# Will this change to a Trainium2 kernel pass its check?

The kernel runs 3 model parts in a row (stable3, qwenmoe, mobilellm) on the 8 cores of one Trainium2 chip. It is written with Tile and Bass and kept as a source tree under src/, which a build step joins into one file. The check builds it, runs it in the instruction-level simulator with the race detector on, and compares the outputs with a reference. The source before the change passes.

## The change

~~~diff
--- a/src/common/exchange.py
+++ b/src/common/exchange.py
@@ -14,7 +14,7 @@
 class Exchange:
     def __init__(self, cx, stack, routes):
         self.cx, self.routes = cx, {r.name: (i, r) for i, r in enumerate(routes)}
-        self.dests, self.arrivals = {r.name: cx.arena.sb(r.name) for r in routes}, {}
+        self.dests = {r.name: cx.arena.sb(r.name) for r in routes}
         self.handle = stack.enter_context(
             cx.tc.collective(replica_groups=GROUPS, shared_outs=[d[:] for d in self.dests.values()], sems=len(routes))
         )
@@ -22,7 +22,7 @@
         i, route = self.routes[name]
         dest, sem = self.dests[name], self.handle.sems[i]
         n = self.handle.remote_dma_broadcast_einops(dest[:], source, remote_sem=sem, **WORDS[route.kind])
-        self.arrivals[name] = self.handle.wait_inc(sem, n, acquire=[dest[:]], block_collective=route.alone)
+        self.handle.wait_inc(sem, n, acquire=[dest[:]], block_collective=route.alone)
         self.cx.stream.advance()
         return dest
 def fold_rows(cx, name, slots, mine, banks, spans, first=True):
--- a/src/common/stream.py
+++ b/src/common/stream.py
@@ -5,7 +5,7 @@
 WINDOW = 2_400_000
 class Load:
     def __init__(self, name, inner, pieces):
-        self.name, self.inner, self.pieces, self.hold = name, tuple(inner), list(pieces), None
+        self.name, self.inner, self.pieces = name, tuple(inner), list(pieces)
     def bytes_of(self, count):
         n = 2 * count
         for d in self.inner:
@@ -30,8 +30,6 @@
         while self.next < len(self.order):
             load, i = self.order[self.next]
             if i == 0:
-                if load.hold and load.hold not in self.cx.exchange.arrivals:
-                    return
                 start = self.head if self.head + load.bytes <= RING else 0
                 if not self.fits(start, load.bytes):
                     return
@@ -46,8 +44,6 @@
         tile = cx.arena.ring(f"{load.name}_{i}", (count, *load.inner), BF, at, parts)
         with cx.tc.tile_critical(done={(sem, 16): [tile]}, name=f"load {load.name} {i}") as section:
             cx.nc.sync.dma_start(out=tile[:], in_=source(cx.ins)).then_inc(sem, 16)
-        if load.hold and i == 0:
-            after(cx, section, cx.exchange.arrivals[load.hold], "a core ahead of the others leaves them HBM's bandwidth")
         under_way = 0
         for earlier, size in reversed(self.started):
             if under_way >= WINDOW:
--- a/src/qwenmoe/config.py
+++ b/src/qwenmoe/config.py
@@ -7,6 +7,7 @@
 STARTS = [0, 128, 256]
 NEXT_T, NEXT = 48, 1152
 A = NEXT // 128
+SPLIT = 1280
 ALL, PAIR = ("core_a", "core_b", "hbm"), ("core_a", "core_b")
 SPEC = {
     "qwenmoe_w_gate": (PAIR, None, "hbm"),
--- a/src/qwenmoe/down.py
+++ b/src/qwenmoe/down.py
@@ -1,12 +1,12 @@
 from src.common.lines import pump
 from src.common.matmul import accumulate
-from src.qwenmoe.config import A, EXPERTS, NEXT_T, ROWS
+from src.qwenmoe.config import A, EXPERTS, NEXT_T, ROWS, SPLIT
 STEPS = [(e, c) for e in range(EXPERTS) for c in range(3)]
-PLACES = {"a": [("q.y0", 0, 5), ("q.y1", 5, 4)], "b": [("q.y2", 9, 4), ("q.y3", 13, 3)]}
+PLACES = {"a": [("q.y0", 0, 5), ("q.y1", 5, 5)], "b": [("q.y2", 10, 3), ("q.y3", 13, 3)]}
 def _matmuls(cx, part, banks, step, i):
     e, c = step
     _, first, n = PLACES[part][i]
-    column, rows = (0 if part == "a" else 128 * A), ROWS[c]
+    column, rows = (0 if part == "a" else SPLIT), ROWS[c]
     w, x = cx.stream.at(f"q.down{part}{e}", c)[:rows], cx.q_hid[e][:rows, c]
     return [
         (banks[i][:, j - first], w[:, 128 * j - column : 128 * (j + 1) - column], x, step == STEPS[0] and j == first, step == STEPS[-1])
@@ -34,10 +34,11 @@
     cx.x2_part, cx.q_part = cx.arena.sb("x2.part"), cx.arena.sb("q.part")
     view = cx.x2_part[:].rearrange("p j (s h t) -> p h j s t", h=2, t=12)
     def copies(bank, first, n):
-        tokens = bank[:, :, :NEXT_T].rearrange("p j (s t) -> p j s t", s=4)
-        yield [(cx.x2_part, view[:, h, first : first + n], tokens) for h in range(2)]
+        some = min(n, A - first)
+        tokens = bank[:, :some, :NEXT_T].rearrange("p j (s t) -> p j s t", s=4)
+        yield [(cx.x2_part, view[:, h, first : first + some], tokens) for h in range(2)]
         yield [(cx.q_part, cx.q_part[:, first : first + n], bank[:])]
-    _down(cx, "a", cx.q_abanks, STEPS[9:], copies, warm="warm7", every=9)
+    _down(cx, "a", cx.q_abanks, STEPS[9:], copies, warm="warm7", every=10)
 def down_b(cx, e):
     if e == 0:
         cx.q_banks = [cx.arena.ps(name) for name, _, _ in PLACES["b"]]
--- a/src/qwenmoe/plan.py
+++ b/src/qwenmoe/plan.py
@@ -2,7 +2,7 @@
 from src.common.exchange import Route
 from src.common.folds import G
 from src.common.stream import Load, pieces
-from src.qwenmoe.config import A, D, EXPERTS, F, HALF, J, NEXT, ROUTED, STARTS, T
+from src.qwenmoe.config import A, D, EXPERTS, F, HALF, J, NEXT, ROUTED, SPLIT, STARTS, T
 BUFFERS = [
     Buf("q.gates", (ROUTED,), BF, "setup", "prepare", T),
     Buf("q.g", (J,), BF, "setup", "q.norm"),
@@ -32,15 +32,15 @@
     Bank("q.stats", 3, (T,)),
     *[Bank(f"q.gu{b}", b, (3, T)) for b in range(3)],
     Bank("q.y0", 4, (5, T)),
-    Bank("q.y1", 5, (4, T)),
-    Bank("q.y2", 6, (4, T)),
+    Bank("q.y1", 5, (5, T)),
+    Bank("q.y2", 6, (3, T)),
     Bank("q.y3", 7, (3, T)),
     *[Bank(f"x2.rows{b}", b, (3, 128), BF, T) for b in (2, 3, 0)],
     Bank("x2.sum", 0, (A, 12)),
     Bank("y1.sum", 6, (J * T // G,), F32, 16 * G),
     *[Bank(f"q.out{b}", b, (4, 128), BF, T) for b in (6, 7, 3, 0)],
 ]
-PARTS = {"a": (0, NEXT), "b": (NEXT, D)}
+PARTS = {"a": (0, SPLIT), "b": (SPLIT, D)}
 def gate_up_loads(experts):
     for e in experts:
         for name in ("gate", "up"):
--- a/src/schedule.py
+++ b/src/schedule.py
@@ -46,13 +46,9 @@
     yield from s_plan.down_loads("c")
     yield from m_plan.mlp_loads()
 assert {s_config.EPS, q_config.EPS, m_config.EPS} == {consts.EPS}
-HOLDS = {"m.vals": "x2"}
 def start_stream(cx):
     cx.x1_slots, cx.x1 = {}, {}
-    order = list(loads())
-    for load in order:
-        load.hold = HOLDS.get(load.name)
-    cx.stream = Stream(cx, order)
+    cx.stream = Stream(cx, loads())
 def open_exchange(cx):
     cx.exchange = Exchange(cx, cx.stack, ROUTES)
 ROUTES = [*s_plan.ROUTES, *q_plan.ROUTES, *m_plan.ROUTES]
~~~

## Review

The diff removes the hold in src/common/stream.py that kept a load back until an exchange arrival, and moves the split of the down weights from 1152 to 1280 columns. From the whole stream file: how are ring slots placed, freed and ordered, and which semaphore does each load use?

~~~text
$ cat -n src/common/stream.py | sed -n '1,80p'
1	from src.common.arena import RING
2	from src.common.base import BF
3	from src.common.order import after
4	SEMS = 8
5	WINDOW = 2_400_000
6	class Load:
7	    def __init__(self, name, inner, pieces):
8	        self.name, self.inner, self.pieces, self.hold = name, tuple(inner), list(pieces), None
9	    def bytes_of(self, count):
10	        n = 2 * count
11	        for d in self.inner:
12	            n *= d
13	        return -(-n // 32) * 32
14	    @property
15	    def bytes(self):
16	        return sum(self.bytes_of(count) for count, _, _ in self.pieces)
17	def pieces(rows, steps, source):
18	    for lo, hi in zip(steps, steps[1:]):
19	        yield hi - lo, rows, lambda ins, lo=lo, hi=hi: source(ins)[:, lo:hi]
20	class Stream:
21	    def __init__(self, cx, loads):
22	        self.cx, self.tiles = cx, {}
23	        self.order = [(load, i) for load in loads for i in range(len(load.pieces))]
24	        self.sems = [cx.tc.alloc_semaphore(f"stream{i}") for i in range(SEMS)]
25	        self.next, self.live, self.head, self.started = 0, [], 0, []
26	        self.advance()
27	    def fits(self, start, size):
28	        return all(start + size <= a or b <= start for a, b, _ in self.live)
29	    def advance(self):
30	        while self.next < len(self.order):
31	            load, i = self.order[self.next]
32	            if i == 0:
33	                if load.hold and load.hold not in self.cx.exchange.arrivals:
34	                    return
35	                start = self.head if self.head + load.bytes <= RING else 0
36	                if not self.fits(start, load.bytes):
37	                    return
38	                self.live.append((start, start + load.bytes, load.name))
39	                self.head, self.tiles[load.name], load.at = start + load.bytes, [], start
40	            self.tiles[load.name].append(self.start(load, i))
41	            self.next += 1
42	    def start(self, load, i):
43	        cx, sem = self.cx, self.sems[len(self.started) % SEMS]
44	        count, parts, source = load.pieces[i]
45	        at, load.at = load.at, load.at + load.bytes_of(count)
46	        tile = cx.arena.ring(f"{load.name}_{i}", (count, *load.inner), BF, at, parts)
47	        with cx.tc.tile_critical(done={(sem, 16): [tile]}, name=f"load {load.name} {i}") as section:
48	            cx.nc.sync.dma_start(out=tile[:], in_=source(cx.ins)).then_inc(sem, 16)
49	        if load.hold and i == 0:
50	            after(cx, section, cx.exchange.arrivals[load.hold], "a core ahead of the others leaves them HBM's bandwidth")
51	        under_way = 0
52	        for earlier, size in reversed(self.started):
53	            if under_way >= WINDOW:
54	                after(cx, section, earlier, "at most WINDOW bytes under way")
55	                break
56	            under_way += size
57	        self.started.append((section, parts * load.bytes_of(count)))
58	        return tile, count
59	    def all(self, *names):
60	        for name in names:
61	            self.check(name)
62	        return [tile for name in names for tile, _ in self.tiles[name]]
63	    def at(self, name, index):
64	        self.check(name)
65	        for tile, count in self.tiles[name]:
66	            if index < count:
67	                return tile[:, index]
68	            index -= count
69	        raise IndexError(name)
70	    def check(self, name):
71	        whole = not any(load.name == name for load, _ in self.order[self.next :])
72	        assert name in self.tiles and whole, f"{name} is not loaded yet; live: {[n for _, _, n in self.live]}"
73	    def retire(self, *names):
74	        for name in names:
75	            del self.tiles[name]
76	        self.live = [x for x in self.live if x[2] not in names]
77	        self.advance()
~~~

Lines 27 to 58 show a ring of RING bytes placed at build time, eight semaphores taken in turn at line 43, and line 54 ordering a load after an earlier one once WINDOW bytes are under way; the hold was set on named loads, and the return at line 34 kept back the loads behind them too. From the diff's plan hunk: which pieces do the two down parts have, and which buffers and banks lie beside them?

~~~text
$ cat -n src/qwenmoe/plan.py | sed -n '1,80p'
1	from src.common.base import BF, F32, Bank, Buf
2	from src.common.exchange import Route
3	from src.common.folds import G
4	from src.common.stream import Load, pieces
5	from src.qwenmoe.config import A, D, EXPERTS, F, HALF, J, NEXT, ROUTED, STARTS, T
6	BUFFERS = [
7	    Buf("q.gates", (ROUTED,), BF, "setup", "prepare", T),
8	    Buf("q.g", (J,), BF, "setup", "q.norm"),
9	    Buf("q.gatesB", (ROUTED, T), F32, "prepare", "q.factors"),
10	    *[Buf(f"q.xg{p}", (HALF, T), BF, "q.norma", "q.gateup") for p in "ab"],
11	    *[Buf(f"q.sq{p}", (HALF, T), BF, "q.norma", "q.factors") for p in "ab"],
12	    *[Buf(f"q.sums{p}", (HALF // 2, T), BF, "q.norma", "q.factors") for p in "ab"],
13	    Buf("q.r", (EXPERTS, T), F32, "q.factors", "q.gateup"),
14	    Buf("q.tmp0", (3, T), F32, "q.gateup", "q.gateup"),
15	    Buf("q.tmp1", (3, T), F32, "q.gateup", "q.gateup"),
16	    *[Buf(f"q.hid{e}", (3, T), BF, "q.norma", "q.downb") for e in range(EXPERTS)],
17	    Buf("q.pick", (12,), BF, "prepare", "x2.take", T),
18	    Buf("x2.part", (A, T), BF, "q.downa", "x2"),
19	    Buf("x2.rows", (NEXT,), BF, "x2", "x2.take", T),
20	    Buf("q.part", (J, T), BF, "q.downa", "y1.sum"),
21	    Buf("y1.mine", (J * T // G,), BF, "y1.sum", "y1.rows", 16 * G),
22	    Buf("q.y", (D,), BF, "y1.rows", "end", T),
23	]
24	ROUTES = [
25	    Route("x2", "scatter rows", (NEXT,), alone=True, parts=T),
26	    Route("y1.slots", "scatter rows", (J * T,)),
27	    Route("y1", "gather spread", (J * T,)),
28	]
29	BANKS = [
30	    Bank("q.gatesB", 6, (ROUTED, T)),
31	    *[Bank(f"q.xT{b}", b, (4, T), BF) for b in (4, 5, 6, 7)],
32	    Bank("q.stats", 3, (T,)),
33	    *[Bank(f"q.gu{b}", b, (3, T)) for b in range(3)],
34	    Bank("q.y0", 4, (5, T)),
35	    Bank("q.y1", 5, (4, T)),
36	    Bank("q.y2", 6, (4, T)),
37	    Bank("q.y3", 7, (3, T)),
38	    *[Bank(f"x2.rows{b}", b, (3, 128), BF, T) for b in (2, 3, 0)],
39	    Bank("x2.sum", 0, (A, 12)),
40	    Bank("y1.sum", 6, (J * T // G,), F32, 16 * G),
41	    *[Bank(f"q.out{b}", b, (4, 128), BF, T) for b in (6, 7, 3, 0)],
42	]
43	PARTS = {"a": (0, NEXT), "b": (NEXT, D)}
44	def gate_up_loads(experts):
45	    for e in experts:
46	        for name in ("gate", "up"):
47	            def half(ins, h, name=name, e=e):
48	                w = ins[f"qwenmoe_w_{name}"][e] if e < ROUTED else ins[f"qwenmoe_w_s{name[0]}"][:, :]
49	                return w.rearrange("(h p j) f -> h p j f", h=2, j=HALF)[h]
50	            yield Load(f"q.{name}{e}", (F,), [
51	                piece for h in range(2) for piece in pieces(128, [0, HALF], lambda ins, half=half, h=h: half(ins, h))
52	            ])
53	def down_loads(part, experts):
54	    lo, hi = PARTS[part]
55	    for e in experts:
56	        def rows(ins, e=e):
57	            w = ins["qwenmoe_w_down"][e] if e < ROUTED else ins["qwenmoe_w_sd"][:, :]
58	            return w[:, lo:hi]
59	        yield Load(f"q.down{part}{e}", (hi - lo,), [
60	            *pieces(128, [0, 1, 2], lambda ins, rows=rows: rows(ins)[: STARTS[2]].rearrange("(c p) d -> p c d", p=128)),
61	            (1, 96, lambda ins, rows=rows: rows(ins)[STARTS[2] :].unsqueeze(1)),
62	        ])
~~~

The stream file also showed that check at lines 70 to 72 asserts that a load has been started before use. From the down hunk: which code issues the matmuls of q.y0 to q.y3, which buffers take the copies, and when are the down parts retired from the ring?

~~~text
$ cat -n src/qwenmoe/down.py | sed -n '1,75p'
1	from src.common.lines import pump
2	from src.common.matmul import accumulate
3	from src.qwenmoe.config import A, EXPERTS, NEXT_T, ROWS
4	STEPS = [(e, c) for e in range(EXPERTS) for c in range(3)]
5	PLACES = {"a": [("q.y0", 0, 5), ("q.y1", 5, 4)], "b": [("q.y2", 9, 4), ("q.y3", 13, 3)]}
6	def _matmuls(cx, part, banks, step, i):
7	    e, c = step
8	    _, first, n = PLACES[part][i]
9	    column, rows = (0 if part == "a" else 128 * A), ROWS[c]
10	    w, x = cx.stream.at(f"q.down{part}{e}", c)[:rows], cx.q_hid[e][:rows, c]
11	    return [
12	        (banks[i][:, j - first], w[:, 128 * j - column : 128 * (j + 1) - column], x, step == STEPS[0] and j == first, step == STEPS[-1])
13	        for j in range(first, first + n)
14	    ]
15	def _down(cx, part, banks, steps, copies, **warm):
16	    experts = sorted({e for e, _ in steps})
17	    early = [m for step in steps[:-1] for i in range(2) for m in _matmuls(cx, part, banks, step, i)]
18	    groups = [
19	        ((early if i == 0 else []) + _matmuls(cx, part, banks, steps[-1], i), bank, copies(bank, first, n))
20	        for i, (bank, (_, first, n)) in enumerate(zip(banks, PLACES[part]))
21	    ]
22	    loads = [f"q.down{part}{e}" for e in experts]
23	    pump(cx, f"expert down {part}", groups, [*cx.stream.all(*loads), *(cx.q_hid[e] for e in experts)], **warm)
24	    cx.stream.retire(*loads)
25	def open_a(cx):
26	    cx.q_abanks = [cx.arena.ps(name) for name, _, _ in PLACES["a"]]
27	def block_a(cx, e):
28	    for step in STEPS[3 * e : 3 * e + 3]:
29	        for i in range(2):
30	            for out, w, x, start, stop in _matmuls(cx, "a", cx.q_abanks, step, i):
31	                last = cx.nc.tensor.matmul(out, w, x, start=start, stop=stop, skip_group_check=True)
32	    return last
33	def down_a(cx):
34	    cx.x2_part, cx.q_part = cx.arena.sb("x2.part"), cx.arena.sb("q.part")
35	    view = cx.x2_part[:].rearrange("p j (s h t) -> p h j s t", h=2, t=12)
36	    def copies(bank, first, n):
37	        tokens = bank[:, :, :NEXT_T].rearrange("p j (s t) -> p j s t", s=4)
38	        yield [(cx.x2_part, view[:, h, first : first + n], tokens) for h in range(2)]
39	        yield [(cx.q_part, cx.q_part[:, first : first + n], bank[:])]
40	    _down(cx, "a", cx.q_abanks, STEPS[9:], copies, warm="warm7", every=9)
41	def down_b(cx, e):
42	    if e == 0:
43	        cx.q_banks = [cx.arena.ps(name) for name, _, _ in PLACES["b"]]
44	    accumulate(cx, [m for step in STEPS[3 * e : 3 * e + 3] for i in range(2) for m in _matmuls(cx, "b", cx.q_banks, step, i)])
45	    cx.stream.retire(f"q.downb{e}")
46	def finish_b(cx):
47	    _down(cx, "b", cx.q_banks, STEPS[9:], lambda bank, first, n: [[(cx.q_part, cx.q_part[:, first : first + n], bank[:])]])
~~~

The results gave the pieces of parts a and b (three per expert) and the matmuls; with the change part a has ten blocks of 128 columns, five in each bank. From down.py line 27: who calls block_a, down_a, down_b and finish_b, where is pump, and who uses the names arrivals and NEXT?

~~~text
$ grep -rnE 'block_a|open_a|down_a|down_b|finish_b|def pump|def accumulate|def after|arrivals|\bNEXT\b|RING|\bPARTS\b|q_abanks|every\b' src
src/qwenmoe/down.py:25:def open_a(cx):
src/qwenmoe/down.py:26:    cx.q_abanks = [cx.arena.ps(name) for name, _, _ in PLACES["a"]]
src/qwenmoe/down.py:27:def block_a(cx, e):
src/qwenmoe/down.py:30:            for out, w, x, start, stop in _matmuls(cx, "a", cx.q_abanks, step, i):
src/qwenmoe/down.py:33:def down_a(cx):
src/qwenmoe/down.py:40:    _down(cx, "a", cx.q_abanks, STEPS[9:], copies, warm="warm7", every=9)
src/qwenmoe/down.py:41:def down_b(cx, e):
src/qwenmoe/down.py:46:def finish_b(cx):
src/qwenmoe/gateup.py:4:from src.qwenmoe.down import block_a, open_a
src/qwenmoe/gateup.py:27:    open_a(cx)
src/qwenmoe/gateup.py:52:                s.pe.mark(block_a(cx, e))
src/qwenmoe/gateup.py:54:        s.uses(s.pe, [*banks, *cx.q_xg.values(), *cx.q_abanks])
src/qwenmoe/config.py:8:NEXT_T, NEXT = 48, 1152
src/qwenmoe/config.py:9:A = NEXT // 128
src/qwenmoe/plan.py:5:from src.qwenmoe.config import A, D, EXPERTS, F, HALF, J, NEXT, ROUTED, STARTS, T
src/qwenmoe/plan.py:19:    Buf("x2.rows", (NEXT,), BF, "x2", "x2.take", T),
src/qwenmoe/plan.py:25:    Route("x2", "scatter rows", (NEXT,), alone=True, parts=T),
src/qwenmoe/plan.py:43:PARTS = {"a": (0, NEXT), "b": (NEXT, D)}
src/qwenmoe/plan.py:54:    lo, hi = PARTS[part]
src/stable3/config.py:8:PARTS = {"a": (0, 1024), "b": (1024, 2048), "c": (2048, 2560)}
src/stable3/output.py:4:from src.stable3.config import PARTS
src/stable3/output.py:12:    nc, a, slots, lo = cx.nc, cx.arena, cx.x1_slots[part], PARTS[part][0]
src/stable3/output.py:31:        lo, hi = PARTS[part]
src/stable3/plan.py:5:from src.stable3.config import CHUNKS, D, DOWN_STEPS, F, FULL, K, LOADS, PARTS, REST, T
src/stable3/plan.py:19:    *[Buf(f"s.part{p}", (hi - lo,), BF, f"s.down{p}", f"x1{p}", T) for p, (lo, hi) in PARTS.items()],
src/stable3/plan.py:24:    *[Route(f"x1{p}.slots", "scatter rows", (hi - lo,), parts=T) for p, (lo, hi) in PARTS.items()],
src/stable3/plan.py:46:    left, right = PARTS[part]
src/schedule.py:75:    ("q.downa", q_down.down_a),
src/schedule.py:88:    ("q.downb", *(partial(q_down.down_b, e=e) for e in range(3)), q_down.finish_b),
src/common/arena.py:2:RING = 132 * 1024
src/common/arena.py:19:        options = [(rest(s, b.bytes, lo, hi), s) for s in starts if RING + s + b.bytes <= TOTAL]
src/common/arena.py:39:        return self.sbuf.tile([b.parts, *b.shape], b.dtype, offset=RING + self.where[name], name=self.tag(name))
src/common/lines.py:28:def pump(cx, name, groups, reads, warm=None, every=0):
src/common/lines.py:33:                if every and count % every == 0:
src/common/stream.py:1:from src.common.arena import RING
src/common/stream.py:33:                if load.hold and load.hold not in self.cx.exchange.arrivals:
src/common/stream.py:35:                start = self.head if self.head + load.bytes <= RING else 0
src/common/stream.py:50:            after(cx, section, cx.exchange.arrivals[load.hold], "a core ahead of the others leaves them HBM's bandwidth")
src/common/order.py:4:def after(cx, later, earlier, why):
src/common/matmul.py:1:def accumulate(cx, jobs):
(42 lines in all)
~~~

The grep named gateup.py line 52 as the caller of block_a, with a mark on what it returns, its last matmul. From there: which down parts does block_a read there, and are marks counted in a way that the larger part changes?

~~~text
$ cat -n src/qwenmoe/gateup.py | sed -n '1,70p'
1	from src.common import glu
2	from src.common.lines import Section
3	from src.qwenmoe.config import EXPERTS, HALF, J, ROUTED, ROWS, STARTS
4	from src.qwenmoe.down import block_a, open_a
5	SPANS = ((slice(0, 2), ROWS[0]), (slice(2, 3), ROWS[2]))
6	def _name(t):
7	    return f"q.{'up' if t % 2 else 'gate'}{t // 2}"
8	def _product(cx, t, bank, part):
9	    first = HALF * "ab".index(part)
10	    for j in range(first, first + HALF):
11	        w = cx.stream.at(_name(t), j)
12	        for c, rows in enumerate(ROWS):
13	            last = cx.nc.tensor.matmul(
14	                bank[:rows, c], w[:, STARTS[c] : STARTS[c] + rows], cx.q_xg[part][:, j - first],
15	                start=j == 0 and c == 0, stop=j == J - 1, skip_group_check=True,
16	            )
17	    return last
18	def first_halves(cx):
19	    a = cx.arena
20	    cx.q_hid, cx.q_gu = [a.sb(f"q.hid{e}") for e in range(EXPERTS)], [a.ps(f"q.gu{b}") for b in range(3)]
21	    for t in range(3):
22	        _product(cx, t, cx.q_gu[t], "a")
23	def second_half(cx):
24	    _product(cx, 0, cx.q_gu[0], "b")
25	def pipeline(cx):
26	    nc, a = cx.nc, cx.arena
27	    open_a(cx)
28	    banks, tmps = cx.q_gu, [a.sb("q.tmp0"), a.sb("q.tmp1")]
29	    made, read = {0: None}, {}
30	    def view(t):
31	        return lambda span, rows: banks[t % 3][:rows, span]
32	    with Section(cx, "experts") as s:
33	        def product(t):
34	            if t - 3 in read:
35	                s.dve.wait(nc.tensor, read[t - 3])
36	            for part in "ab" if t > 2 else "b":
37	                last = _product(cx, t, banks[t % 3], part)
38	            made[t] = s.pe.mark(last)
39	            tiles = cx.stream.all(_name(t))
40	            s.uses(s.pe, tiles if t > 2 else tiles[len(tiles) // 2 :])
41	        product(1)
42	        for e in range(EXPERTS):
43	            tmp = tmps[e % 2]
44	            read[2 * e] = glu.shape(cx, s, SPANS, view(2 * e), tmp, cx.q_r[:, ROUTED], made[2 * e])
45	            if e + 1 < EXPERTS:
46	                product(2 * e + 2)
47	            read[2 * e + 1] = glu.finish(cx, s, SPANS, view(2 * e + 1), tmp, cx.q_r[:, e], cx.q_hid[e], made[2 * e + 1])
48	            s.uses(s.dve, [cx.q_hid[e]])
49	            if e + 1 < EXPERTS:
50	                product(2 * e + 3)
51	                s.dve.wait(nc.tensor, read[2 * e + 1])
52	                s.pe.mark(block_a(cx, e))
53	                s.uses(s.pe, [*cx.stream.all(f"q.downa{e}"), cx.q_hid[e]])
54	        s.uses(s.pe, [*banks, *cx.q_xg.values(), *cx.q_abanks])
55	        s.uses(s.act, tmps)
56	        s.uses(s.dve, [*banks, *tmps, cx.q_r])
57	    cx.stream.retire(*(_name(t) for t in range(2 * EXPERTS)), *(f"q.downa{e}" for e in range(EXPERTS - 1)))
~~~

The grep also placed pump at lines.py line 28 with every at line 33. From down.py line 40, which now passes ten: how does pump interleave matmuls, copies and warm work, and which semaphores and counts does it hold?

~~~text
$ cat -n src/common/lines.py | sed -n '1,80p'
1	class Line:
2	    def __init__(self, sem):
3	        self.sem, self.count = sem, 0
4	    def mark(self, ins):
5	        ins.then_inc(self.sem, 1)
6	        self.count += 1
7	        return self.count
8	    def wait(self, engine, value):
9	        engine.wait_ge(self.sem, value)
10	class Section:
11	    def __init__(self, cx, name, warm=None):
12	        self.cx, self.name, self.done, self.warm = cx, name, {}, warm and cx.arena.ps(warm)
13	        if not hasattr(cx, "line_sems"):
14	            cx.line_sems = {n: cx.tc.alloc_semaphore(f"line_{n}") for n in ("pe", "act", "dve")}
15	    def __enter__(self):
16	        self.pe, self.act, self.dve = (Line(self.cx.line_sems[n]) for n in ("pe", "act", "dve"))
17	        self.guard = self.cx.tc.tile_critical(done=self.done, name=self.name)
18	        self.guard.__enter__()
19	        return self
20	    def uses(self, line, tiles):
21	        self.done.setdefault((line.sem, line.count), []).extend(tiles)
22	    def beat(self, columns=256):
23	        self.cx.nc.tensor.matmul(self.warm[:, :columns], self.cx.eye[:], self.cx.dull[:, :columns], start=True, stop=True)
24	    def __exit__(self, *error):
25	        if self.warm is not None:
26	            self.uses(self.pe, [self.warm, self.cx.eye, self.cx.dull])
27	        return self.guard.__exit__(*error)
28	def pump(cx, name, groups, reads, warm=None, every=0):
29	    nc, count = cx.nc, 0
30	    with Section(cx, name, warm) as s:
31	        for i, (matmuls, bank, copies) in enumerate(groups):
32	            for dst, w, x, start, stop in matmuls:
33	                if every and count % every == 0:
34	                    s.beat()
35	                count += 1
36	                last = nc.tensor.matmul(dst, w, x, start=start, stop=stop, skip_group_check=True)
37	            value = s.pe.mark(last)
38	            on_act = (len(groups) - i) % 2
39	            engine, line = (nc.scalar, s.act) if on_act else (nc.vector, s.dve)
40	            copy = nc.scalar.copy if on_act else nc.vector.tensor_copy
41	            s.pe.wait(engine, value)
42	            for some in copies:
43	                for _, out, view in some:
44	                    ins = copy(out, view)
45	                line.mark(ins)
46	                s.uses(line, [tile for tile, _, _ in some])
47	            s.uses(line, [bank])
48	        s.uses(s.pe, reads)
~~~

The grep placed the calls of down_a and down_b in schedule.py at lines 75 and 88, where the diff also removes HOLDS. From there: in which order are loads listed and stages run?

~~~text
$ cat -n src/schedule.py | sed -n '22,101p'
22	from src.stable3 import config as s_config
23	from src.stable3 import gateup as s_gateup
24	from src.stable3 import norm as s_norm
25	from src.stable3 import output as s_output
26	from src.stable3 import plan as s_plan
27	class Context:
28	    def __init__(self, tc, ins, outs):
29	        self.tc, self.nc, self.ins, self.outs = tc, tc.nc, ins, outs
30	def loads():
31	    gate_up, down = q_plan.gate_up_loads, q_plan.down_loads
32	    yield from s_plan.gate_up_loads()
33	    yield from s_plan.down_loads("a")
34	    yield from s_plan.down_loads("b")
35	    yield from gate_up([0, 1])
36	    yield from down("a", [0])
37	    yield from gate_up([2])
38	    yield from down("a", [1])
39	    yield from gate_up([3])
40	    yield from down("a", [2, 3])
41	    yield from m_plan.key_loads()
42	    yield from m_plan.qkv_loads()
43	    yield from m_plan.value_loads()
44	    yield from m_plan.out_loads()
45	    yield from down("b", range(4))
46	    yield from s_plan.down_loads("c")
47	    yield from m_plan.mlp_loads()
48	assert {s_config.EPS, q_config.EPS, m_config.EPS} == {consts.EPS}
49	HOLDS = {"m.vals": "x2"}
50	def start_stream(cx):
51	    cx.x1_slots, cx.x1 = {}, {}
52	    order = list(loads())
53	    for load in order:
54	        load.hold = HOLDS.get(load.name)
55	    cx.stream = Stream(cx, order)
56	def open_exchange(cx):
57	    cx.exchange = Exchange(cx, cx.stack, ROUTES)
58	ROUTES = [*s_plan.ROUTES, *q_plan.ROUTES, *m_plan.ROUTES]
59	BUFFERS = [*consts.BUFFERS, *s_plan.BUFFERS, *q_plan.BUFFERS, *m_plan.BUFFERS, *(r.buffer() for r in ROUTES)]
60	BANKS = [*consts.BANKS, *s_plan.BANKS, *q_plan.BANKS, *m_plan.BANKS]
61	SCHEDULE = (
62	    ("setup", s_norm.load, tables.log_exp, open_exchange, consts.setup, start_stream, q_norm.load, m_prepare.load),
63	    ("s.norm", partial(warm, count=80), s_norm.norm, tables.silu, consts.identify, s_norm.pick),
64	    ("s.gateup", s_gateup.gateup, tables.log_exp),
65	    ("s.downa", partial(s_output.send, part="a")),
66	    ("s.downb", partial(s_output.send, part="b")),
67	    ("x1a", partial(s_output.share, part="a")),
68	    ("x1b", partial(s_output.share, part="b")),
69	    ("prepare", q_norm.prepare, m_prepare.angles, m_prepare.rope_matrix, m_prepare.picks, consts.spreads, m_output.pick,
70	     s_output.pick_spread, s_output.keep_warm),
71	    ("q.norma", partial(q_norm.norm, part="a"), partial(q_norm.add_squares, part="a"), q_gateup.first_halves),
72	    ("q.norm", partial(q_norm.norm, part="b"), q_gateup.second_half, partial(q_norm.add_squares, part="b")),
73	    ("q.factors", q_norm.factors, tables.silu),
74	    ("q.gateup", q_gateup.pipeline, tables.log_exp),
75	    ("q.downa", q_down.down_a),
76	    ("x2", q_output.share),
77	    ("m.keys", m_prepare.start_keys, m_prepare.keys),
78	    ("x2.take", q_output.take),
79	    ("m.qkv", m_qkv.tokens, m_qkv.project),
80	    ("m.rotate", m_qkv.rotate),
81	    ("m.newvals", m_qkv.new_values),
82	    ("m.scores", m_attend.scores),
83	    ("m.softmax", m_attend.softmax_rows),
84	    ("m.weights", m_attend.weights),
85	    ("m.values", m_attend.values),
86	    ("m.oproj", m_oproj.oproj),
87	    ("x3", m_oproj.share),
88	    ("q.downb", *(partial(q_down.down_b, e=e) for e in range(3)), q_down.finish_b),
89	    ("y1", q_output.send_rest),
90	    ("s.downc", partial(s_output.send, part="c")),
91	    ("x3.take", m_oproj.take),
92	    ("m.mlp", m_mlp.norm, tables.silu),
93	    ("m.gateup", m_mlp.gateup),
94	    ("y1.sum", q_output.sum_rest),
95	    ("m.down", m_mlp.down),
96	    ("m.out", m_output.share, partial(s_output.store, parts="ab")),
97	    ("x1c", s_output.share_c),
98	    ("m.sum", m_output.total),
99	    ("y1.rows", q_output.rows, partial(s_output.store, parts="c"), m_output.store),
100	    ("end",),
101	)
~~~

The schedule gave the load order; gateup.py line 57 retires eight gate and up loads and downa0 to 2 together, and pump shows the copies on two lines, untouched in count. Open hazards: ring fit and the line 72 assertion, reuse of eight semaphores, sync queue order, early m.vals. From stream.py line 73: which lines retire, and how are the other stable3 and qwen loads cut?

~~~text
$ grep -rnE 'retire\(|Load\(|pieces\(|def .*loads|^(PARTS|STEPS|DOWN_STEPS|LOADS|REST|FULL|CHUNKS|K|D|T|F|J|HALF|EXPERTS|ROUTED|[A-Z], [A-Z]).* = .*[0-9]|nc\.sync' src
src/qwenmoe/down.py:4:STEPS = [(e, c) for e in range(EXPERTS) for c in range(3)]
src/qwenmoe/down.py:24:    cx.stream.retire(*loads)
src/qwenmoe/down.py:45:    cx.stream.retire(f"q.downb{e}")
src/qwenmoe/gateup.py:57:    cx.stream.retire(*(_name(t) for t in range(2 * EXPERTS)), *(f"q.downa{e}" for e in range(EXPERTS - 1)))
src/qwenmoe/config.py:1:T, D, EPS = 96, 2048, 1e-06
src/qwenmoe/config.py:2:J = D // 128
src/qwenmoe/config.py:3:HALF = J // 2
src/qwenmoe/config.py:4:ROUTED, F = 3, 704 // 2
src/qwenmoe/config.py:5:EXPERTS = ROUTED + 1
src/qwenmoe/output.py:34:    cx.nc.sync.dma_start(out=cx.outs[1][:, :], in_=y[:])
src/qwenmoe/plan.py:43:PARTS = {"a": (0, NEXT), "b": (NEXT, D)}
src/qwenmoe/plan.py:44:def gate_up_loads(experts):
src/qwenmoe/plan.py:50:            yield Load(f"q.{name}{e}", (F,), [
src/qwenmoe/plan.py:51:                piece for h in range(2) for piece in pieces(128, [0, HALF], lambda ins, half=half, h=h: half(ins, h))
src/qwenmoe/plan.py:53:def down_loads(part, experts):
src/qwenmoe/plan.py:59:        yield Load(f"q.down{part}{e}", (hi - lo,), [
src/qwenmoe/plan.py:60:            *pieces(128, [0, 1, 2], lambda ins, rows=rows: rows(ins)[: STARTS[2]].rearrange("(c p) d -> p c d", p=128)),
src/stable3/down.py:16:    cx.stream.retire(name)
src/stable3/gateup.py:28:    cx.stream.retire(*(f"s.{name}{lo}" for lo, *_ in LOADS for name in ("gate", "up")))
src/stable3/norm.py:13:        nc.sync.dma_start(out=cx.s_x[name][:], in_=cx.ins["stable3_x"][:, lo:hi])
src/stable3/config.py:1:T, D, EPS = 96, 2560, 1e-06
src/stable3/config.py:2:K = D // 128
src/stable3/config.py:3:F = 6912 // 8
src/stable3/config.py:4:FULL, REST = divmod(F, 128)
src/stable3/config.py:5:CHUNKS = FULL + 1
src/stable3/config.py:7:LOADS = [[0, 4], [4, 12], [12, 16, 20]]
src/stable3/config.py:8:PARTS = {"a": (0, 1024), "b": (1024, 2048), "c": (2048, 2560)}
src/stable3/config.py:9:DOWN_STEPS = [0, 2, 4, 5, 6]
src/stable3/output.py:32:        cx.nc.sync.dma_start(out=cx.outs[0][:, lo:hi], in_=cx.x1[part][:])
src/stable3/plan.py:39:def gate_up_loads():
src/stable3/plan.py:44:            yield Load(f"s.{name}{steps[0]}", (F,), pieces(128, steps, source))
src/stable3/plan.py:45:def down_loads(part):
src/stable3/plan.py:51:    yield Load(f"s.down{part}", (right - left,), [*pieces(128, DOWN_STEPS, full), (1, REST, last)])
src/mobilellm/config.py:1:T, D, EPS = 48, 1152, 1e-06
src/mobilellm/config.py:2:J = D // 128
src/mobilellm/config.py:4:B, KV, G, E, S = 12, 3, 3, 64, 192
src/mobilellm/output.py:13:    cx.nc.sync.dma_start(out=cx.outs[2][:, :], in_=cx.y2[:])
src/mobilellm/mlp.py:34:    cx.stream.retire("m.gate", "m.up")
src/mobilellm/mlp.py:46:    cx.stream.retire("m.down")
src/mobilellm/plan.py:80:    yield from pieces(128, steps, lambda ins: ins[f"mobilellm_{name}"][:1024].rearrange("(p j) f -> p j f", j=HEAD))
(67 lines in all)
~~~

The grep gave the stable3 and qwen sizes and several retire lines, but cut off the rest of its list; the last line printed is mobilellm/plan.py line 80. Still open: whether the ring holds these loads at the stage that asserts them. How are the key, qkv, value, out and mlp loads cut?

~~~text
$ cat -n src/mobilellm/plan.py | sed -n '52,125p'
52	BANKS = [
53	    Bank("m.kT1", 1, (SLOTS, 128), BF),
54	    Bank("m.kT2", 2, (SLOTS, 128), BF),
55	    Bank("m.stats", 3, (12,)),
56	    Bank("m.cs", 6, (3, 32)),
57	    Bank("x2.own", 5, (J, 12)),
58	    Bank("m.qkv", 2, (9, 12)),
59	    Bank("m.v", 5, (KV * E,), BF, 12),
60	    Bank("m.newk", 1, (36,)),
61	    Bank("m.rope", 3, (ROWS,)),
62	    Bank("m.vrows", 5, (E,), F32, ROWS),
63	    Bank("m.scores", 4, (S + 2,), F32, ROWS),
64	    Bank("m.pT3", 3, (SLOTS // 2, ROWS), BF),
65	    Bank("m.pT1", 1, (SLOTS // 2, ROWS), BF),
66	    Bank("m.mix", 0, (2, ROWS)),
67	    Bank("m.whole", 3, (5, 12)),
68	    Bank("m.o", 5, (J, 12)),
69	    *[Bank(f"x3.rows{b}", b, (3, 128), BF, 12) for b in (3, 4, 1)],
70	    Bank("x3.sum4", 4, (5, T)),
71	    Bank("x3.sum5", 5, (4, T)),
72	    Bank("m.stats3", 3, (T,)),
73	    Bank("m.gate", 1, (M, T)),
74	    Bank("m.up", 2, (M, T)),
75	    *[Bank(f"m.down{i}", b, (384,), F32, T) for i, b in enumerate((4, 5, 3))],
76	    Bank("y2.sum", 1, (D // G,), F32, G * OWN),
77	]
78	def _head(name, step=HEAD):
79	    steps = range(0, HEAD + 1, step)
80	    yield from pieces(128, steps, lambda ins: ins[f"mobilellm_{name}"][:1024].rearrange("(p j) f -> p j f", j=HEAD))
81	    yield 1, 128, lambda ins: ins[f"mobilellm_{name}"][1024:].unsqueeze(1)
82	def _rows(name):
83	    return lambda ins: ins[f"mobilellm_{name}"][:, :].rearrange("(p j) f -> p j f", j=J)
84	def _cache(name):
85	    def source(ins):
86	        flat = ins[f"mobilellm_{name}_past"][:, :, :, :].rearrange("b k s e -> (b k s e)")
87	        return flat.rearrange("(g q f) -> q g f", q=128, f=SLOTS * E)
88	    return source
89	def key_loads():
90	    yield Load("m.keys", (SLOTS * E,), pieces(128, [0, 4, GROUPS], _cache("k")))
91	def qkv_loads():
92	    yield Load("m.k", (KV * E,), _head("w_k"))
93	    yield Load("m.v", (KV * E,), _head("w_v"))
94	    yield Load("m.q", (Q,), _head("w_q", 4))
95	def value_loads():
96	    yield Load("m.vals", (SLOTS * E,), pieces(128, [0, 4, GROUPS], _cache("v")))
97	def out_loads():
98	    yield Load("m.wo", (D,), [
99	        *pieces(128, range(5), lambda ins: ins["mobilellm_w_o"][0:512, :].rearrange("(c p) d -> p c d", p=128)),
100	        (1, 64, lambda ins: ins["mobilellm_w_o"][512:576, :].unsqueeze(1)),
101	    ])
102	def mlp_loads():
103	    yield Load("m.gate", (HID,), pieces(128, [0, J], _rows("w_gate")))
104	    yield Load("m.up", (HID,), pieces(128, [0, 5, J], _rows("w_up")))
105	    yield Load("m.down", (D,), pieces(128, range(M + 1), lambda ins: ins["mobilellm_w_down"][:, :].rearrange("(c p) d -> p c d", p=128)))
~~~

The lines gave the cuts of the m loads, though SLOTS, GROUPS, HEAD, HID, M and Q, on which most of their sizes rest, are unprinted; it is likely that all stay well below RING after gateup.py line 57 retires. From stream.py line 46, arena.ring places the tile: from which pools and at which offsets do the ring and bank tiles come?

~~~text
$ cat -n src/common/arena.py | sed -n '1,60p'
1	from src.common.base import P
2	RING = 132 * 1024
3	TOTAL = 206 * 1024
4	BANK = 2048
5	def pack(buffers, stages):
6	    at = {s: i for i, s in enumerate(stages)}
7	    placed, where = [], {}
8	    def rest(start, size, lo, hi):
9	        latest = -1
10	        for off, length, first, last in placed:
11	            if off < start + size and start < off + length:
12	                if first <= hi and lo <= last:
13	                    return None
14	                latest = max(latest, last if last < lo else -1)
15	        return latest
16	    for b in sorted(buffers, key=lambda b: (b.dies != stages[-1], at[b.born], -b.bytes, b.name)):
17	        lo, hi = at[b.born], at[b.dies]
18	        starts = sorted({0, *(off + length for off, length, _, _ in placed)})
19	        options = [(rest(s, b.bytes, lo, hi), s) for s in starts if RING + s + b.bytes <= TOTAL]
20	        options = [o for o in options if o[0] is not None]
21	        assert options, f"SBUF plan: no room for {b.name}"
22	        where[b.name] = min(options)[1]
23	        placed.append((where[b.name], b.bytes, lo, hi))
24	    return where
25	class Arena:
26	    def __init__(self, tc, stack, buffers, banks, stages):
27	        self.sbuf = stack.enter_context(tc.sbuf_pool(name="arena", bufs=1))
28	        self.psum = stack.enter_context(tc.psum_pool(name="banks", bufs=1))
29	        self.buffers = {b.name: b for b in buffers}
30	        self.banks = {b.name: b for b in banks}
31	        assert len(self.buffers) == len(buffers) and len(self.banks) == len(banks)
32	        self.where = pack(buffers, stages)
33	        self.made = 0
34	    def tag(self, name):
35	        self.made += 1
36	        return f"{name}_{self.made}".replace(".", "_")
37	    def sb(self, name):
38	        b = self.buffers[name]
39	        return self.sbuf.tile([b.parts, *b.shape], b.dtype, offset=RING + self.where[name], name=self.tag(name))
40	    def ring(self, name, shape, dtype, offset, parts=P):
41	        return self.sbuf.tile([parts, *shape], dtype, offset=offset, name=self.tag(name))
42	    def ps(self, name):
43	        b = self.banks[name]
44	        return self.psum.tile([b.parts, *b.shape], b.dtype, offset=b.bank * BANK, name=self.tag(name))
~~~

Both ring tiles and banks come from Tile pools at fixed offsets (lines 37 to 44), and no Buf of the diff changed, so pack places the buffers as before. From stream.py lines 47 and 48: what do the pages say of a done semaphore that a later critical section reuses, and of block_collective in the exchange, where the hold's wait stood?

~~~text
$ grep -rnE 'tile_critical|block_collective|reus(e|ed|ing).*sem|sem.*reus(e|ed|ing)' docs
(library or docs, not printed)
~~~

The grep pointed to docs/trainium-docs/programming-models/02-tile.md, line 140 for a section with a done mapping, line 118 for the raw body, and line 324 for own semaphores; none of the lines matched block_collective. From line 140: what does Tile do when later sections reuse a done semaphore before the earlier load's reader has waited, and does it add an order between those loads?

~~~text
$ cat -n docs/trainium-docs/programming-models/02-tile.md | sed -n '116,178p'
(library or docs, not printed)
~~~

The page answered the reuse question: by 02-tile.md line 157 Tile counts a semaphore listed in done= until the context closes and, increments from other cores aside (line 174), holds an increment back while the earlier section on it is short of its count, so the loads of stream.py line 43 do not mix counts. The pages showed nothing of block_collective. SLOTS, GROUPS, HID, Q and the body of after were not read. Does the changed kernel pass the check?

## Verdict

1. The change moves the down split from 1152 to 1280 columns (ten and six blocks) and drops the hold that kept m.vals behind x2.
2. Columns: down.py computes both parts from PLACES and SPLIT (128 * 10), so q.part receives 0 to 9 and 10 to 15. The x2 copies take five and min(5, 9 - 5) = 4 blocks, as x2.part needs.
3. Banks: q.y1 takes 5 * 96 * 4 = 1920 of 2048 bytes; start at j == first is what q.y0 already did with five columns.
4. Ring: up3 ends at 71680 and still waits for s.downa (69120 to 83456); downa3 at 79360 to 87040 waits for s.downb. The pipeline needs downa0 to downa2, which fit. fits (stream.py 27-28) refuses overlaps of live loads. Mobile sizes were partly unread, so their fit is likely.
5. Semaphores: stream.py line 43 reuses eight; by 02-tile.md line 157 a load's increment on a listed one is held back while the earlier section on it is short of its count.
6. Queue order: the early m.vals load likely waits for ring readers in the pipeline, whose own loads come earlier in the order. The removed wait named bandwidth as its reason.
7. The weightiest risk is a blocked sync queue or the assertion of line 72. The exchange's use of queues stayed unread and open, but no cycle was seen. The kernel likely passes.

Forecast: passes.

## The check

~~~text
tile_stack_stable3_qwenmoe_mobilellm.py: 39 modules, 1372 lines
Relative error of output 0 in the simulator: 3.004e-03
Relative error of output 1 in the simulator: 4.557e-03
Relative error of output 2 in the simulator: 5.948e-03
1 passed
~~~

## What the pass rests on

The check passed, though it does not show why. With the hold gone, loads after m.vals are placed as soon as gateup.py line 57 retires, likely over the bytes of q.downa0. What do SLOTS, GROUPS, HID, Q, HEAD and M equal, so that the ring offsets of q.downb and s.downc can be worked out?

~~~text
$ grep -rnE '^[A-Z][A-Z0-9_, ]* = .*' src/mobilellm/config.py
1:T, D, EPS = 48, 1152, 1e-06
2:J = D // 128
3:HEAD = 8
4:B, KV, G, E, S = 12, 3, 3, 64, 192
5:ROWS = B * KV * G
6:GROUPS, SLOTS = 9, 6
7:COUPLES = 20
8:Q = KV * G * E
9:HID = 3072 // 8
10:M = HID // 128
11:SCALE = 0.125
12:OWN = T // 8
13:OUT = [slice(384 * i, 384 * (i + 1)) for i in range(3)]
14:ALL, PAIR = ("core_a", "core_b", "hbm"), ("core_a", "core_b")
15:SPEC = {
~~~

One more order between loads comes from after, which stream.py line 54 calls and the earlier grep placed at order.py line 4. Does after make a later load wait for more than the earlier load itself, so that a load over q.downa0 could be ordered behind the matmuls by another road?

~~~text
$ cat -n src/common/order.py | sed -n '1,30p'
1	from concourse import mybir
2	def _instruction(x):
3	    return x if isinstance(x, mybir.Instruction) else x.ins
4	def after(cx, later, earlier, why):
5	    info = mybir.DependencyInfo(mybir.DependencyClass.Sync, mybir.DependencyReason.DATA)
6	    cx.tc.add_manual_dep(_instruction(later), _instruction(earlier).name, info, reason=why)
~~~

The config gave GROUPS 9, SLOTS 6, Q 576 and HID 384, and order.py line 6 adds only a dependency on the earlier load. So q.downb3 starts at 9216 and its third piece covers 12288 to 13824, inside the first piece of q.downa0 at 11264 to 13824. Does the value listed at gateup.py line 53 alone keep that load behind block_a?

With the hold gone, q.downb3 and s.downc are placed over q.downa0 as soon as gateup.py line 57 retires it. Line 53 lists q.downa0 at the PE count that line 52 raises after the last matmul of block_a. Listing it before that mark declares the tile finished at the count of product(3). The load over its bytes then waits for product(3) but not for the matmuls of block_a(0) that still read it, so the race detector should report a write by DMA against a PE read.

~~~diff
--- a/src/qwenmoe/gateup.py
+++ b/src/qwenmoe/gateup.py
@@ -49,8 +49,8 @@
             if e + 1 < EXPERTS:
                 product(2 * e + 3)
                 s.dve.wait(nc.tensor, read[2 * e + 1])
+                s.uses(s.pe, [*cx.stream.all(f"q.downa{e}"), cx.q_hid[e]])
                 s.pe.mark(block_a(cx, e))
-                s.uses(s.pe, [*cx.stream.all(f"q.downa{e}"), cx.q_hid[e]])
         s.uses(s.pe, [*banks, *cx.q_xg.values(), *cx.q_abanks])
         s.uses(s.act, tmps)
         s.uses(s.dve, [*banks, *tmps, cx.q_r])
~~~

The build should pass, and the simulator should stop with a RaceCondition between a stream load, likely of q.downb3 or s.downc, and a PE matmul of block_a that reads q.downa0.

~~~text
tile_stack_stable3_qwenmoe_mobilellm.py: 39 modules, 1372 lines
E   concourse.bass_interp.WorkerRaceCondition: Worker process crashed during simulation: 1 (exit code 1), 2 (exit code 1), 3 (exit code 1), 4 (exit code 1), 5 (exit code 1), 6 (exit code 1), 7 (exit code 1), 8 (exit code 1)
E   Worker 1 raised bass_rust.RaceCondition: Single-core race (core 0)
E   WRITE(q_downb3_1_172_1736) without proper synchronization with prior op READ(q_downa0_0_71_736) which is PE instruction #867, but this WRITE is only synchronized with PE instructions through #866. The current op is SDMA packets on HWDGE queue of SP (qSPDynamicHW) engines 0,1,2,3,4,5,6,7,8,9,10,11,12,13,14,15 (#74 on engine 0).
E   Prior Instruction I-1286 :  PE Matmult wait:S[stream2]>=64 out=[dt.float32@q_y0_146_1170_set:[[480, 128], [1, 96]]] in=[dt.bfloat16@q_hid0_132_1039_set:[[288, 128], [1, 96]], dt.bfloat16@q_downa0_0_71_736_set:[[1280, 128], [1, 128]]] start_tensor_calc=True stop_tensor_calc=False tile_size=(128, 128) tile_position=(0, 0)  layer=timed_kernel
E   Current Instruction I-1739 :  SP DMACopy wait:S[stream0]>=144 out=[dt.bfloat16@q_downb3_1_172_1736_set:[[768, 128], [1, 768]]] in=[dt.bfloat16@qwenmoe_w_sd_set+263424:[[2048, 128], [1, 768]]] queue=qSPDynamicHW mode=Copy oob_is_err=True cce_op=AluOpType.bypass single_packet=False ant_dge_precooked=True  update:S[stream0]+=16 layer=timed_kernel
E   Prior READ AP: PhysicalAccessPattern(ap=[[1280, 128], [1, 128]], offset=0, dtype=dt.bfloat16, dynamic_ap_info=None, memref='q_downa0_0_71_736', memsetref='q_downa0_0_71_736_set', shape_register=None, bass_ap=None)
E   Current WRITE AP: PhysicalAccessPattern(ap=[[768, 128], [1, 768]], offset=0, dtype=dt.bfloat16, dynamic_ap_info=None, memref='q_downb3_1_172_1736', memsetref='q_downb3_1_172_1736_set', shape_register=None, bass_ap=None)
E   Shadow view of prior READ:953
E   Shadow view of current WRITE:1189
E   Prior Instruction Traceback:
E     File "test_sim_stack_stable3_qwenmoe_mobilellm.py", line 1161, in test_tile_stack_stable3_qwenmoe_mobilellm
E       _rtest()
E     File "test_sim_stack_stable3_qwenmoe_mobilellm.py", line 867, in test_tile_stack_stable3_qwenmoe_mobilellm
E       _ret = tile_stack_stable3_qwenmoe_mobilellm_kernel(tc, ins, outs)
E     File "src/main.py:8, in tile_stack_stable3_qwenmoe_mobilellm_kernel
E       schedule__run(tc, ins, outs)
E     File "src/schedule.py:105, in schedule__run
E       part(cx)
E     File "src/qwenmoe/gateup.py:53, in qwenmoe_gateup__pipeline
E       s.pe.mark(qwenmoe_down__block_a(cx, e))
E     File "src/qwenmoe/down.py:31, in qwenmoe_down__block_a
E       last = cx.nc.tensor.matmul(out, w, x, start=start, stop=stop, skip_group_check=True)
E   Current Instruction Traceback:
E     File "test_sim_stack_stable3_qwenmoe_mobilellm.py", line 1161, in test_tile_stack_stable3_qwenmoe_mobilellm
E       _rtest()
E     File "test_sim_stack_stable3_qwenmoe_mobilellm.py", line 867, in test_tile_stack_stable3_qwenmoe_mobilellm
E       _ret = tile_stack_stable3_qwenmoe_mobilellm_kernel(tc, ins, outs)
E     File "src/main.py:8, in tile_stack_stable3_qwenmoe_mobilellm_kernel
E       schedule__run(tc, ins, outs)
E     File "src/schedule.py:105, in schedule__run
E       part(cx)
E     File "src/qwenmoe/gateup.py:57, in qwenmoe_gateup__pipeline
E       cx.stream.retire(*(qwenmoe_gateup___name(t) for t in range(2 * qwenmoe_config__EXPERTS)), *(f"q.downa{e}" for e in range(qwenmoe_config__EXPERTS - 1)))
E     File "src/common/stream.py:73, in retire
E       self.advance()
E     File "src/common/stream.py:38, in advance
E       self.tiles[load.name].append(self.start(load, i))
E     File "src/common/stream.py:46, in start
E       cx.nc.sync.dma_start(out=tile[:], in_=source(cx.ins)).then_inc(sem, 16)
E   caused by RuntimeError: in instruction I-1739: OpDebugInfo(OpDebugInfoData { op_name: None, tensorizer_id: None, filename: Some("tile_stack_stable3_qwenmoe_mobilellm.py"), lineno: Some(275), bass_funcname: Some("common_stream__Stream.start"), kernel_name: Some("test_tile_stack_stable3_qwenmoe_mobilellm:timed_kernel"), 
E   (The other workers' errors are in this exception's `raised`, and on stderr.)
1 failed
~~~

## Why

In src/qwenmoe/gateup.py, line 52 marks the last matmul of block_a on the PE semaphore, and line 53 then lists the q.downa tiles and q.hid at that count. In the changed kernel line 57 retires q.downa0, and Stream.advance in src/common/stream.py starts q.downb3, whose second piece (10752 to 12288) overlaps the first piece of q.downa0 (11264 to 13824). With the listing moved ahead of the mark, that load was synchronized with PE only through #866, short of #867, which reads q.downa0, and RaceCondition was raised. The runs do not isolate the column split, the PSUM banks or the removed hold. To carry away: with these tiles listed at the count after block_a's mark the kernel passed, before and after the change; listed ahead of that mark, the changed kernel raced.

Read before the verdict: src/common/stream.py:1-80, src/qwenmoe/plan.py:1-80, src/qwenmoe/down.py:1-75, src/qwenmoe/gateup.py:1-70, src/common/lines.py:1-80, src/schedule.py:22-101, src/mobilellm/plan.py:52-125, src/common/arena.py:1-60, docs/trainium-docs/programming-models/02-tile.md:116-178.
